# Will this change to a Trainium2 kernel pass its check?

The kernel runs 4 model parts in a row (lintf, samvit, mingru, tinystar) on the 8 cores of one Trainium2 chip. It is written with Tile and Bass and kept as a source tree under src/, which a build step joins into one file. The check builds it, runs it in the instruction-level simulator with the race detector on, and compares the outputs with a reference. The source before the change passes.

## The change

~~~diff
--- a/src/common/env.py
+++ b/src/common/env.py
@@ -12,6 +12,7 @@
     stream: Any = None
     shared: Any = None
     vectors_used: int = 0
+    split: Any = None
     y0: Any = None
     y1: Any = None
     y2: Any = None
--- a/src/common/exchange.py
+++ b/src/common/exchange.py
@@ -23,6 +23,13 @@
         inc = self.cc.remote_dma_broadcast_einops(dst, src, remote_sem=sem, repeat=pattern)
         self.cc.wait_inc(sem, inc, acquire=[dst])
         return self.cc.last_trigger
+    def gather_from(self, senders, dst_of, src, dst):
+        sem, last = self.slots.pop(0), None
+        for arm in self.env.tc.SwitchCoreId([POOL], n=ARMS):
+            me = rank_of(arm)
+            for r in range(CORES) if me in senders else ():
+                self.cc.remote_dma(dst_of(me), src, remote_sem=sem, **route(arm, (me + r) % CORES))
+            self.cc.wait_inc(sem, sum(engines_to(arm, me, r) for r in senders), acquire=[dst])
     def scatter_all(self, dst, src, pattern):
         sem = self.slots.pop(0)
         inc = self.cc.remote_dma_broadcast_einops(dst, src, remote_sem=sem, rearrange=pattern)
--- a/src/common/mm.py
+++ b/src/common/mm.py
@@ -1,3 +1,4 @@
+from src.common.types import ALU
 def contract(env, out, steps, opened=False, last=True):
     done = []
     for i, (lhs, rhs) in enumerate(steps):
@@ -9,6 +10,15 @@
     env.nc.tensor.matmul(
         out, lhsT=env.const.ident[0:n, 0:n], rhs=x, start=False, stop=late, skip_group_check=late
     )
+def split_rows(env, tenant, tag, ps, first, width):
+    nc, (rows, n) = env.nc, ps.shape
+    key = tenant.name + tag
+    if first == 0:
+        env.split[key] = [tenant.tile(f"{tag}_{part}", [rows, width]) for part in ("hi", "lo")]
+    hi, lo = (tile[:, first : first + n] for tile in env.split[key])
+    nc.scalar.copy(out=hi, in_=ps)
+    nc.vector.tensor_tensor(out=lo, in0=ps, in1=hi, op=ALU.subtract)
+    return env.split[key]
 def columns_of(env, ps, weight, moving, first=0, halves=1):
     blocks, kt = ps.shape[1], weight.shape[1]
     for i in range(blocks):
--- a/src/lintf/mlp.py
+++ b/src/lintf/mlp.py
@@ -1,34 +1,36 @@
-from src.common.mm import columns_of, contract
+from src.common.mm import add_rows, columns_of, contract, split_rows
 from src.common.norms import layer_norm
 from src.common.turn import normed_columns
-from src.common.types import ACT, ALU, F32, P
+from src.common.types import ACT, P
 from src.lintf import config as c
 def open_banks(env, plan):
     plan.ps_up = [env.arena.bank(bank, [P, c.CHUNK, c.ROWS]) for bank in c.BANKS["up"]]
     plan.ps_y = env.arena.bank(c.BANKS["y"], [c.ROWS, c.D])
-    plan.vec.open_rows(plan.ps_y[:], "b_mdown")
     for j, ps in enumerate(plan.ps_up):
         plan.vec.open_columns(ps[:], "b_mup", j * c.CHUNK)
+    plan.vec.open_rows(plan.ps_y[:], "b_mdown")
 def normed(env, plan):
     xn = layer_norm(env, plan.t, "m", [(0, plan.ps_o[:])], c.EPS, c.D)
-    plan.x1 = plan.t.tile("x1", [c.ROWS, c.D], F32)
-    open_banks(env, plan)
     plan.hm = plan.t.tile("hm", [P, c.KT, c.ROWS])
     normed_columns(
         env, c.BANKS["turn_m"], xn, lambda k: plan.hm[:, k, :], plan.vec, "g_m", "b_m", c.KT, runs=True
     )
-    env.nc.scalar.copy(out=plan.x1[:], in_=plan.ps_o[:])
+    open_banks(env, plan)
+    plan.x1 = split_rows(env, plan.t, "x1", plan.ps_o[:], 0, c.D)
 def mlp(env, plan):
     nc = env.nc
     hid = plan.t.tile("hid", [P, c.HT, c.ROWS])
     def down(j):
         steps = [(hid[:, j * c.CHUNK + i, :], plan.down[j][:, i, :]) for i in range(c.CHUNK)]
         contract(env, plan.ps_y[:], steps, opened=True, last=j == len(plan.down) - 1)
+    for part in plan.x1:
+        add_rows(env, plan.ps_y[:], part[:])
     for j, ps in enumerate(plan.ps_up):
         columns_of(env, ps, plan.up, lambda k: plan.hm[:, k, :], first=j * c.CHUNK)
         nc.scalar.activation(out=hid[:, j * c.CHUNK : (j + 1) * c.CHUNK, :], in_=ps[:], func=ACT.Gelu_apprx_tanh)
         if j:
             down(j - 1)
     down(len(plan.ps_up) - 1)
-    nc.vector.tensor_tensor(out=env.y0[:], in0=plan.ps_y[:], in1=plan.x1[:], op=ALU.add)
+def round_out(env, plan):
+    env.nc.scalar.copy(out=env.y0[:], in_=plan.ps_y[:])
 
--- a/src/lintf/qkv.py
+++ b/src/lintf/qkv.py
@@ -24,10 +24,10 @@
     contract(env, plan.ps_v[:], [(plan.h[:, k, :], w["w_v"][:, k, :]) for k in range(c.KT)], opened=True)
     plan.k = t.tile("k", [c.ROWS, c.D])
     plan.low, plan.exp = t.tile("low", [P, c.D]), t.tile("exp", [P, c.D])
+    env.nc.scalar.copy(out=plan.v[:, :, 0 : c.E], in_=plan.ps_v[:].rearrange("p (h e) -> p h e", e=c.E))
     for a in (0, c.D // 2):
         half = slice(a, a + c.D // 2)
         elu_plus_one(env, plan.k[:, half], plan.ps_k[:, half], plan.low[:, half], plan.exp[:, half])
-    env.nc.scalar.copy(out=plan.v[:, :, 0 : c.E], in_=plan.ps_v[:].rearrange("p (h e) -> p h e", e=c.E))
 def queries(env, plan):
     columns_of(env, plan.ps_q, plan.weights["w_q"], lambda k: plan.h[:, k, :])
     plan.q = plan.t.tile("q", [P, c.KT, c.ROWS])
--- a/src/mingru/config.py
+++ b/src/mingru/config.py
@@ -13,5 +13,5 @@
     PREFIX + "b_u": (ALL,), PREFIX + "b_f": (ALL,),
 }
 VECTORS = dict(rows=("b_u", "b_f", "b_o"), runs=(("g_a", 1), ("g_m", 1)))
-BANKS = dict(vec=3, turn_a=(3, 0), f=4, u=5, y=6, o=7, turn_m=(2, 3), gate=(4, 0), up=(5, 1), down=6)
+BANKS = dict(vec=3, turn_a=(3, 7), f=4, u=5, y=6, o=7, turn_m=(2, 3), gate=(4, 0), up=(5, 1), down=6)
 
--- a/src/mingru/gates.py
+++ b/src/mingru/gates.py
@@ -4,15 +4,18 @@
 from src.common.turn import normed_columns
 from src.common.types import ACT, ALU, F32, P
 from src.mingru import config as c
-def share_rows(env, plan):
-    xn = rms_norm(env, plan.t, "a", env.y1[:, 0 : c.D], c.EPS)
+def share_rows(env, plan, x):
+    xn = rms_norm(env, plan.t, "a", x, c.EPS)
     own = plan.t.tile("h_own", [P, c.KT, c.BLOCK])
     normed_columns(env, c.BANKS["turn_a"], xn, lambda k: own[:, k, :], plan.vec, "g_a", None, c.KT, runs=True)
     plan.h = env.shared["mg_h"]
-    sent = env.ex.gather_all(plan.h[:], own[:].rearrange("p k t -> p (k t)"), "R p f -> S p R f")
+    sent = env.ex.gather_from(
+        range(c.BLOCKS), lambda r: plan.h[:, r, :], own[:].rearrange("p k t -> p (k t)"), plan.h[:]
+    )
+    return sent
+def hand_rows(env, plan):
     plan.x = env.shared["mg_x"]
     env.ex.hand_rows(plan.x, env.y1[:, 0 : c.D], lambda r: r * c.BLOCK if r < c.BLOCKS else c.ROWS, c.BLOCK, c.PARTS)
-    return sent
 def gates(env, plan):
     nc, t = env.nc, plan.t
     half = t.tile("half", [P, 1], F32)
--- a/src/mingru/mlp.py
+++ b/src/mingru/mlp.py
@@ -1,5 +1,5 @@
 from src.common.act import twice_silu
-from src.common.mm import add_rows, contract
+from src.common.mm import add_rows, contract, split_rows
 from src.common.norms import rms_norm
 from src.common.turn import normed_columns
 from src.common.types import ALU, F32, P
@@ -16,8 +16,7 @@
     xn = rms_norm(env, t, "m", plan.ps_o[:], c.EPS)
     h = t.tile("hm", [P, c.KT, c.SLOT])
     normed_columns(env, c.BANKS["turn_m"], xn, lambda k: h[:, k, :], plan.vec, "g_m", None, c.KT, runs=True)
-    plan.x1 = t.tile("x1", [c.SLOT, c.D], F32)
-    nc.scalar.copy(out=plan.x1[:], in_=plan.ps_o[:])
+    plan.x1 = split_rows(env, t, "x1", plan.ps_o[:], 0, c.D)
     hid = t.tile("hid", [P, c.HT, c.SLOT])
     shape = [P, c.GROUP, c.SLOT]
     for j in range(c.HT // c.GROUP):
@@ -35,9 +34,13 @@
             out=hid[:, j * c.GROUP : (j + 1) * c.GROUP, :], in0=twice[:], scalar=0.5, in1=both[1][:],
             op0=ALU.mult, op1=ALU.mult,
         )
-    y = env.arena.bank(c.BANKS["down"], [c.SLOT, c.D])
-    contract(env, y[:], [(hid[:, m, :], plan.down[m // c.GROUP][:, m % c.GROUP, :]) for m in range(c.HT)])
-    nc.vector.tensor_tensor(out=env.y2[:], in0=y[:], in1=plan.x1[:], op=ALU.add)
+    y = plan.ps_y = env.arena.bank(c.BANKS["down"], [c.SLOT, c.D])
+    for i, part in enumerate(plan.x1):
+        ident = env.const.ident[0 : c.SLOT, 0 : c.SLOT]
+        nc.tensor.matmul(y[:], lhsT=ident, rhs=part[:], start=i == 0, stop=False)
+    contract(env, y[:], [(hid[:, m, :], plan.down[m // c.GROUP][:, m % c.GROUP, :]) for m in range(c.HT)], opened=True)
+def round_out(env, plan):
+    env.nc.scalar.copy(out=env.y2[:], in_=plan.ps_y[:])
 def send_out(env, plan):
     rows = env.shared["mg_out"]
     pieces = [
--- a/src/samvit/mlp.py
+++ b/src/samvit/mlp.py
@@ -1,7 +1,7 @@
-from src.common.mm import add_rows, columns_of, contract
+from src.common.mm import add_rows, columns_of, contract, split_rows
 from src.common.norms import layer_norm
 from src.common.turn import normed_columns
-from src.common.types import ACT, ALU, F32, P
+from src.common.types import ACT, P
 from src.samvit import config as c
 OWN, OTHER = slice(0, c.ROWS), slice(c.ROWS, 2 * c.ROWS)
 def open_pair_sums(env, plan, banks, bias):
@@ -31,9 +31,8 @@
     plan.hm = env.shared["sv_hm"]
     last = normed_columns(env, c.BANKS["turn_m"], xn, lambda k: plan.hm[:, 0, k, :], plan.vec, "g_m", "b_m", c.KT)
     env.ex.swap([(plan.hm[:, 1, :, :], plan.hm[:, 0, :, :])])
-    plan.x1 = plan.t.tile("x1", [c.ROWS, c.D], F32)
     for first, ps in parts:
-        env.nc.scalar.copy(out=plan.x1[:, first : first + ps.shape[1]], in_=ps)
+        plan.x1 = split_rows(env, plan.t, "x1", ps, first, c.D)
     return last
 def open_banks(env, plan):
     plan.ps_up = [env.arena.bank(bank, [P, c.CHUNK, P]) for bank in c.BANKS["up"]]
@@ -48,13 +47,16 @@
         nc.scalar.activation(out=hid[:, j * c.CHUNK : (j + 1) * c.CHUNK, :], in_=ps[:], func=ACT.Gelu_apprx_tanh)
     def steps(a, z):
         return [(hid[:, m, :], plan.down[m // c.CHUNK][:, m % c.CHUNK, a:z]) for m in range(c.HT)]
-    last = send_sums(env, plan, plan.ps_y, "y", steps)
-    plan.own = t.tile("own", [c.ROWS, c.D], F32)
     for ps, (a, z) in zip(plan.ps_y, c.WIDE):
-        nc.vector.tensor_tensor(out=plan.own[:, a:z], in0=ps[OWN, :], in1=plan.x1[:, a:z], op=ALU.add)
-    return last
+        for part in plan.x1:
+            add_rows(env, ps[OWN, :], part[:, a:z])
+    return send_sums(env, plan, plan.ps_y, "y", steps)
 def finish(env, plan):
-    env.nc.vector.tensor_tensor(out=env.y1[:], in0=plan.own[:], in1=plan.got[:], op=ALU.add)
+    for ps, (a, z) in zip(plan.ps_y, c.WIDE):
+        add_rows(env, ps[OWN, :], plan.got[:, a:z], late=True)
+def round_out(env, plan):
+    for ps, (a, z) in zip(plan.ps_y, c.WIDE):
+        env.nc.vector.tensor_copy(out=env.y1[:, a:z], in_=ps[OWN, :])
 def send_out(env, plan):
     rows = env.shared["sv_out"]
     env.ex.to_root("sv", [(lambda r: rows[r * c.ROWS : (r + 1) * c.ROWS, :], env.y1[:])])
--- a/src/samvit/qkv.py
+++ b/src/samvit/qkv.py
@@ -12,8 +12,8 @@
     vec.open_columns(plan.ps_k[:], "b_k")
     vec.open_columns(plan.ps_q[:], "b_q")
     vec.open_rows(plan.ps_v[:], "b_v")
-def normed(env, plan):
-    xn = layer_norm(env, plan.t, "a", [(0, env.y0[0 : c.ROWS, :])], c.EPS, c.SRC, c.STATS, c.REPEAT)
+def normed(env, plan, x):
+    xn = layer_norm(env, plan.t, "a", [(0, x)], c.EPS, c.SRC, c.STATS, c.REPEAT)
     plan.h = env.shared["sv_ha"]
     last = normed_columns(
         env, c.BANKS["turn_a"], xn, lambda k: plan.h[:, 0, k, :], plan.vec, "g_a", "b_a", 4, again=((4, 0), (5, 1))
--- a/src/schedule.py
+++ b/src/schedule.py
@@ -55,6 +55,7 @@
     env.y2 = h.keep("y2", [mg.SLOT, mg.D])
 def run(env):
     hand_over(env)
+    env.split = {}
     with by_hand(env), env.tc.collective(replica_groups=GROUP, shared_outs=env.shared.remote(), sems=SLOTS) as cc:
         env.ex = Exchange(env, cc)
         env.stream = Stream(env, 8)
@@ -67,97 +68,106 @@
     a.load_x(env)
     stream.run(a.first.loads)
     a.vec.clear()
-    up = a.up_loads(env)
-    stream.run(a.attention_loads(env) + up[:1])
+    stream.run(a.attention_loads(env))
     env.const = Consts(env, ts.ROWS)
     a.clear(env)
     load_table(env, ACT.Exp)
     for p in (b, d):
         p.vec.clear()
-    warm(env, 6, 10)
+    warm(env, 6, 8)
     a.first.widen()
+    lf_qkv.normed(env, a)
     lf_qkv.open_banks(env, a)
-    lf_qkv.normed(env, a)
     lf_qkv.keys_values(env, a)
     lf_state.part(env, a)
     sent = lf_state.share(env, a)
-    stream.run(up[1:] + a.down_loads(env), after=sent)
+    stream.run(a.up_loads(env) + a.down_loads(env), after=sent)
     b.load_bias(env)
     stream.run(b.vec.loads + b.attention_loads(env))
     env.const.later(env)
     lf_qkv.queries(env, a)
     lf_mix.open_bank(env, a)
+    warm(env, 6, 12)
     lf_state.total(env, a)
     lf_mix.mix(env, a)
     lf_mix.project(env, a)
     load_table(env, ACT.Gelu_apprx_tanh)
     a.vec.widen()
+    warm(env, 6, 8)
     lf_mlp.normed(env, a)
     lf_mlp.mlp(env, a)
-    b.vec.turn(sv.BANKS["vec"])
 def samvit(env, a, b, d):
     stream, g = env.stream, Mingru(env)
     g.vec.clear()
-    sv_qkv.open_banks(env, b)
-    last = sv_qkv.normed(env, b)
-    stream.run(b.up_loads(env), after=last)
+    b.vec.turn(sv.BANKS["vec"])
+    last = sv_qkv.normed(env, b, a.ps_y[0 : sv.ROWS, :])
+    lf_mlp.round_out(env, a)
+    stream.run(b.up_loads(env) + (down := b.down_loads(env))[:4], after=last)
     load_table(env, ACT.Exp)
     lf_out.send_out(env, a)
+    sv_qkv.open_banks(env, b)
     sv_attn.open_scores(env, b)
+    warm(env, 3, 6)
     sv_qkv.heads(env, b)
     sv_attn.scores(env, b)
     sv_attn.weights(env, b)
     sv_mlp.open_projection(env, b)
     sv_attn.mix(env, b)
     last = sv_mlp.project(env, b)
-    down = b.down_loads(env)
-    stream.run(down[:3], after=last)
+    stream.run(down[4:], after=last)
     load_table(env, ACT.Gelu_apprx_tanh)
     last = sv_mlp.share_normed(env, b)
-    stream.run(down[3:] + g.loads(env), after=last)
+    stream.run(g.loads(env) + d.cache_loads(env, "k_past"), after=last)
     sv_mlp.open_banks(env, b)
+    warm(env, 3, 8)
     last = sv_mlp.mlp(env, b)
-    stream.run(d.vec.loads + d.cache_loads(env, "k_past"), after=last)
+    mlp = g.mlp_loads(env)
+    stream.run(d.vec.loads + mlp[:1], after=last)
     sv_mlp.finish(env, b)
-    mingru(env, b, g, d)
-def mingru(env, b, g, d):
+    mingru(env, b, g, d, mlp)
+def mingru(env, b, g, d, mlp):
     stream = env.stream
     g.vec.turn(mg.BANKS["vec"])
     g.vec.widen()
-    sent = mg_gates.share_rows(env, g)
-    mlp = g.mlp_loads(env)
-    stream.run(mlp[:1], after=sent)
+    last = mg_gates.share_rows(env, g, b.ps_y[0][0 : mg.BLOCK, :])
+    sv_mlp.round_out(env, b)
+    stream.run(mlp[1:3], after=last)
+    mg_gates.hand_rows(env, g)
     sv_mlp.send_out(env, b)
+    warm(env, 2, 10)
     mg_gates.gates(env, g)
     sent = mg_gates.recur(env, g)
     d.place_weights(env)
-    stream.run(mlp[1:], after=sent)
-    stream.run(d.loads(env, ("w_k", "w_v", "w_q")) + d.cache_loads(env, "v_past") + d.loads(env, ("w_o", "w_up", "w_down")))
+    stream.run(mlp[3:], after=sent)
+    stream.run(d.loads(env, ("w_q", "w_k", "w_v")) + d.cache_loads(env, "v_past") + d.loads(env, ("w_o", "w_up", "w_down")))
     d.vec.turn(ts.BANKS["vec"])
     d.vec.widen()
     ts_cache.turn_keys(env, d, range(ts.DUOS))
     mg_mlp.open_projection(env, g)
     mg_mlp.project(env, g)
+    warm(env, 0, 8)
     mg_mlp.mlp(env, g)
     tinystar(env, g, d)
 def tinystar(env, g, d):
-    ts_qkv.open_banks(env, d)
-    ts_qkv.normed(env, d)
+    ts_qkv.normed(env, d, g.ps_y[0 : ts.ROWS, :])
+    mg_mlp.round_out(env, g)
     load_table(env, ACT.Exp)
     mg_mlp.send_out(env, g)
+    ts_qkv.open_banks(env, d)
+    ts_qkv.queries(env, d)
     ts_qkv.new_entries(env, d)
-    ts_qkv.queries(env, d)
     ts_cache.order_values(env, d)
     ts_attn.scores(env, d)
     ts_attn.weights(env, d)
+    ts_mlp.open_projection(env, d)
     ts_attn.mix(env, d)
-    ts_mlp.open_projection(env, d)
     ts_mlp.project(env, d)
     load_table(env, ACT.Gelu_apprx_tanh)
     ts_mlp.share_normed(env, d)
     ts_mlp.open_banks(env, d)
     for store in (lf_out.store, sv_mlp.store, mg_mlp.store):
         store(env)
+    warm(env, 0, 8)
     ts_mlp.mlp(env, d)
     ts_mlp.finish(env, d)
     ts_mlp.send_out(env, d)
--- a/src/tinystar/attn.py
+++ b/src/tinystar/attn.py
@@ -14,12 +14,15 @@
 def weights(env, plan):
     nc, t = env.nc, plan.t
     plan.pt = t.tile("pt", [P, c.CHUNKS, c.DUOS * c.LANES])
-    for i, (ps, (first, n)) in enumerate(zip(plan.s, SETS)):
+    parts = []
+    for i, (ps, (_, n)) in enumerate(zip(plan.s, SETS)):
         rows = n * c.LANES
         low = t.tile(f"low{i}", [rows, 1], F32)
         nc.vector.tensor_reduce(out=low[:], in_=ps[:], axis=FREE, op=ALU.max, negate=True)
         p, total = t.tile(f"p{i}", [rows, c.KEYS]), t.tile(f"total{i}", [rows, 1], F32)
         nc.scalar.activation(out=p[:], in_=ps[:], func=ACT.Exp, bias=low[:], accum_out=total[:])
+        parts.append((p, total, rows))
+    for i, ((p, total, rows), (first, n)) in enumerate(zip(parts, SETS)):
         nc.vector.reciprocal(out=total[:], in_=total[:])
         nc.vector.tensor_scalar(out=p[:], in0=p[:], scalar1=total[:], scalar2=None, op0=ALU.mult)
         turned = env.arena.bank(c.BANKS["pt"][i], [P, c.CHUNKS, rows], BF16)
--- a/src/tinystar/qkv.py
+++ b/src/tinystar/qkv.py
@@ -9,8 +9,7 @@
     plan.ps_q = [env.arena.bank(bank, [c.ROWS, z - a]) for bank, (a, z) in zip(c.BANKS["q"], c.WIDE)]
     for ps, (a, _) in zip(plan.ps_q, c.WIDE):
         vec.open_rows(ps[:], "b_q", a)
-def normed(env, plan):
-    x = env.y2[0 : c.ROWS, :]
+def normed(env, plan, x):
     parts = [(0, x), (c.SRC, x[:, 0 : c.D - c.SRC])]
     xn = layer_norm(env, plan.t, "a", parts, c.EPS, c.D, c.STATS, c.REPEAT)
     plan.h = plan.t.tile("h", [P, c.KT, c.ROWS])
~~~

## Review

The diff rewrites src/schedule.py so that PSUM banks of one stage are read after the next stage begins, and adds warm calls on fixed banks. The first question is how the current schedule orders the stages and where the bank helper comes from.

~~~text
$ cat -n src/schedule.py | sed -n '1,80p'
1	from src.common.consts import Consts
2	from src.common.exchange import GROUP, Exchange
3	from src.common.handover import Handover
4	from src.common.mm import warm
5	from src.common.order import by_hand, load_table
6	from src.common.stream import Stream
7	from src.common.types import ACT, P
8	from src.lintf import config as lf
9	from src.lintf import mix as lf_mix
10	from src.lintf import mlp as lf_mlp
11	from src.lintf import out as lf_out
12	from src.lintf import qkv as lf_qkv
13	from src.lintf import state as lf_state
14	from src.lintf.plan import Plan as Lintf
15	from src.mingru import config as mg
16	from src.mingru import gates as mg_gates
17	from src.mingru import mlp as mg_mlp
18	from src.mingru.plan import Plan as Mingru
19	from src.samvit import attn as sv_attn
20	from src.samvit import config as sv
21	from src.samvit import mlp as sv_mlp
22	from src.samvit import qkv as sv_qkv
23	from src.samvit.plan import Plan as Samvit
24	from src.tinystar import attn as ts_attn
25	from src.tinystar import cache as ts_cache
26	from src.tinystar import config as ts
27	from src.tinystar import mlp as ts_mlp
28	from src.tinystar import qkv as ts_qkv
29	from src.tinystar.plan import Plan as Tinystar
30	SLOTS = 15
31	def shards():
32	    return {**lf.SHARDS, **sv.SHARDS, **mg.SHARDS, **ts.SHARDS}
33	def hand_over(env):
34	    h = env.shared = Handover(env)
35	    h.receive("lf_parts", [P, 8, lf.STATE])
36	    h.receive("sv_ha", [P, 2, sv.KT, sv.ROWS])
37	    h.receive("sv_o", [sv.ROWS, sv.D])
38	    h.receive("sv_hm", [P, 2, sv.KT, sv.ROWS])
39	    h.receive("sv_y", [sv.ROWS, sv.D])
40	    h.receive("mg_h", [P, 8, mg.KT * mg.BLOCK])
41	    h.receive("mg_x", [mg.SLOT, mg.D], clear=True)
42	    h.receive("mg_g", [P, 8, mg.SLOT])
43	    h.receive("ts_h", [P, 8, ts.KT * ts.ROWS])
44	    h.receive("ts_parts", [ts.TOTAL, ts.D])
45	    h.receive("ts_out", [ts.TOTAL, ts.D])
46	    h.receive_dram("lf_out", [lf.POSITIONS, lf.D])
47	    h.receive_dram("sv_out", [sv.POSITIONS, sv.D])
48	    h.receive_dram("mg_out", [mg.ROWS, mg.D])
49	    h.keep("sv_bias", [P, sv.HEADS, 2, sv.ROWS])
50	    h.keep("sv_q", [P, sv.PAIRS, 2, sv.WINDOW], clear=True)
51	    h.keep("mg_slots", [P, 8, mg.SLOT], clear=True)
52	    h.keep("ts_q", [P, ts.DUOS, ts.LANES], clear=True)
53	    env.y0 = h.keep("y0", [lf.ROWS, lf.D])
54	    env.y1 = h.keep("y1", [sv.ROWS, sv.D])
55	    env.y2 = h.keep("y2", [mg.SLOT, mg.D])
56	def run(env):
57	    hand_over(env)
58	    with by_hand(env), env.tc.collective(replica_groups=GROUP, shared_outs=env.shared.remote(), sems=SLOTS) as cc:
59	        env.ex = Exchange(env, cc)
60	        env.stream = Stream(env, 8)
61	        a, b, d = Lintf(env), Samvit(env), Tinystar(env)
62	        lintf(env, a, b, d)
63	        samvit(env, a, b, d)
64	def lintf(env, a, b, d):
65	    stream = env.stream
66	    a.first.clear()
67	    a.load_x(env)
68	    stream.run(a.first.loads)
69	    a.vec.clear()
70	    up = a.up_loads(env)
71	    stream.run(a.attention_loads(env) + up[:1])
72	    env.const = Consts(env, ts.ROWS)
73	    a.clear(env)
74	    load_table(env, ACT.Exp)
75	    for p in (b, d):
76	        p.vec.clear()
77	    warm(env, 6, 10)
78	    a.first.widen()
79	    lf_qkv.open_banks(env, a)
80	    lf_qkv.normed(env, a)
~~~

Lines 33-63 show the shared buffers and one collective; they do not show the bank placing. The new rows of src/schedule.py read a.ps_y, b.ps_y and g.ps_y after a stage ends, so bank numbers decide. The question is which banks each configuration names and where every bank is taken.

~~~text
$ grep -rnE 'BANKS =|bank\(|^    (vec|turn|q|k|v|up|down|y|s|o|pt)[a-z_]*=|BANKS\[|^(ROWS|SLOT|BLOCK|D|WIDE|BLOCKS|PARTS|POSITIONS)\b.*=' src
src/tinystar/config.py:3:ROWS, TOTAL = 12, 96
src/tinystar/config.py:14:WIDE = ((0, 512), (512, 768))
src/tinystar/config.py:22:BANKS = dict(
src/tinystar/config.py:23:    vec=3, cache=(3, 7), turn_a=(2, 7), q=(3, 4), new=5, turn_q=6, s=(0, 2), pt=(4, 5), mix=7, o=(0, 1), turn_m=(2, 7),
src/tinystar/config.py:24:    up=3, part=(4, 5), y=(6, 0),
src/tinystar/mlp.py:7:    plan.ps_o = [env.arena.bank(bank, [c.ROWS, z - a]) for bank, (a, z) in zip(c.BANKS["o"], c.WIDE)]
src/tinystar/mlp.py:16:    plan.ps_up = env.arena.bank(c.BANKS["up"], [P, c.HT, c.TOTAL])
src/tinystar/mlp.py:22:    normed_columns(env, c.BANKS["turn_m"], xn, lambda k: own[:, k, :], plan.vec, "g_m", "b_m", c.KT, runs=True)
src/tinystar/mlp.py:39:        ps = env.arena.bank(c.BANKS["part"][i], [c.TOTAL, z - a])
src/tinystar/mlp.py:46:    plan.ps_y = [env.arena.bank(bank, [c.ROWS, z - a]) for bank, (a, z) in zip(c.BANKS["y"], c.WIDE)]
src/tinystar/attn.py:7:    for (first, n), bank in zip(SETS, c.BANKS["s"]):
src/tinystar/attn.py:8:        ps = env.arena.bank(bank, [n * c.LANES, c.KEYS])
src/tinystar/attn.py:25:        turned = env.arena.bank(c.BANKS["pt"][i], [P, c.CHUNKS, rows], BF16)
src/tinystar/attn.py:36:    ps = env.arena.bank(c.BANKS["mix"], [P, c.DUOS, c.LANES])
src/tinystar/cache.py:6:        ps = env.arena.bank(c.BANKS["cache"][duo % 2], [P, c.PAST], BF16)
src/tinystar/qkv.py:8:    plan.ps_new = env.arena.bank(c.BANKS["new"], [P, 2 * P])
src/tinystar/qkv.py:9:    plan.ps_q = [env.arena.bank(bank, [c.ROWS, z - a]) for bank, (a, z) in zip(c.BANKS["q"], c.WIDE)]
src/tinystar/qkv.py:18:        env, c.BANKS["turn_a"], xn, lambda k: plan.h[:, k, :], plan.vec, "g_a", "b_a", c.KT, runs=True
src/tinystar/qkv.py:42:    ps = env.arena.bank(c.BANKS["turn_q"], [P, c.HEADS, c.ROWS], BF16)
src/samvit/config.py:3:POSITIONS, ROWS, WINDOW = 512, 64, 128
src/samvit/config.py:13:WIDE = ((0, 512), (512, 768))
src/samvit/config.py:20:BANKS = dict(
src/samvit/config.py:21:    vec=0, turn_a=(0, 7), k=1, v=2, q=4, s=(5, 6), pt=(7, 0), mix=1, o=(2, 3), turn_m=(7, 0), up=(4, 5, 6), y=(1, 0),
src/samvit/mlp.py:8:    out = [env.arena.bank(bank, [P, z - a]) for bank, (a, z) in zip(banks, c.WIDE)]
src/samvit/mlp.py:20:    plan.ps_o = open_pair_sums(env, plan, c.BANKS["o"], "b_o")
src/samvit/mlp.py:32:    last = normed_columns(env, c.BANKS["turn_m"], xn, lambda k: plan.hm[:, 0, k, :], plan.vec, "g_m", "b_m", c.KT)
src/samvit/mlp.py:39:    plan.ps_up = [env.arena.bank(bank, [P, c.CHUNK, P]) for bank in c.BANKS["up"]]
src/samvit/mlp.py:42:    plan.ps_y = open_pair_sums(env, plan, c.BANKS["y"], "b_down")
src/samvit/attn.py:7:    for j, bank in enumerate(c.BANKS["s"]):
src/samvit/attn.py:8:        ps = env.arena.bank(bank, [c.WINDOW, c.HALF, c.WINDOW])
src/samvit/attn.py:25:    for j, bank in enumerate(c.BANKS["pt"]):
src/samvit/attn.py:28:        turned = env.arena.bank(bank, [P, c.HALF, P], BF16)
src/samvit/attn.py:37:    ps = env.arena.bank(c.BANKS["mix"], [P, c.PAIRS, c.WINDOW])
src/samvit/qkv.py:10:    plan.ps_k, plan.ps_q = (env.arena.bank(b[n], [P, c.PAIRS, c.WINDOW]) for n in ("k", "q"))
src/samvit/qkv.py:11:    plan.ps_v = env.arena.bank(b["v"], [c.WINDOW, c.HEADS * c.E])
src/samvit/qkv.py:19:        env, c.BANKS["turn_a"], xn, lambda k: plan.h[:, 0, k, :], plan.vec, "g_a", "b_a", 4, again=((4, 0), (5, 1))
src/schedule.py:89:    lf_mix.open_bank(env, a)
src/schedule.py:97:    b.vec.turn(sv.BANKS["vec"])
src/schedule.py:125:    g.vec.turn(mg.BANKS["vec"])
src/schedule.py:136:    d.vec.turn(ts.BANKS["vec"])
(77 lines in all)
~~~

The list breaks off before the last of its 77 lines. The mingru BANKS line stands in the diff, the lintf banks are not shown yet; samvit has y=(1, 0), vec=0, turn_a=(0, 7) and tinystar turn_a=(2, 7). The banks come from env.arena.bank; the question is how src/common/arena.py places and retires a bank.

~~~text
$ cat -n src/common/arena.py | sed -n '1,80p'
1	from src.common.types import BF16, F32, P, size_of
2	KB = 1024
3	BANK = 2 * KB
4	BANKS = 8
5	ALIGN = 32
6	LIMIT = 207 * KB
7	SIZES = (
8	    ("const", 3 * KB),
9	    ("vectors", 3 * KB),
10	    ("work", 24 * KB),
11	    ("shared", 30 * KB),
12	    ("cache", 26912),
13	    ("weights_a", 48 * KB),
14	    ("weights_b", 72 * KB),
15	)
16	def _zones():
17	    zones, at = {}, 0
18	    for name, size in SIZES:
19	        zones[name] = (at, size)
20	        at += size
21	    assert at <= LIMIT, at
22	    return zones
23	ZONES = _zones()
24	def bytes_of(shape, dtype):
25	    n = size_of(dtype)
26	    for extent in shape[1:]:
27	        n *= extent
28	    return n
29	class Tenant:
30	    def __init__(self, arena, zone, name):
31	        self.arena, self.zone, self.name = arena, zone, name
32	        self.start, self.size = ZONES[zone]
33	        self.used = 0
34	    def tile(self, name, shape, dtype=BF16):
35	        at = self.used
36	        self.used += -(-bytes_of(shape, dtype) // ALIGN) * ALIGN
37	        assert self.used <= self.size, f"{self.zone}: {self.name}.{name} ends at {self.used} of {self.size}"
38	        return self.arena.sbuf.tile(list(shape), dtype, name=f"{self.name}_{name}", offset=self.start + at)
39	class Arena:
40	    def __init__(self, sbuf, psum):
41	        self.sbuf, self.psum = sbuf, psum
42	        self._serial = 0
43	    def tenant(self, zone, name):
44	        return Tenant(self, zone, name)
45	    def bank(self, first, shape, dtype=F32):
46	        assert shape[0] <= P and first * BANK + bytes_of(shape, dtype) <= BANKS * BANK, (first, shape)
47	        self._serial += 1
48	        return self.psum.tile(list(shape), dtype, name=f"bank{first}_{self._serial}", offset=first * BANK)
~~~

src/samvit/config.py lines 20-21 gave the samvit banks. The tiles are turned through normed_columns, named in the diff from src/common/turn.py. The question is in which order that helper takes its banks, transposes and drains them.

~~~text
$ cat -n src/common/turn.py | sed -n '1,60p'
1	from src.common.types import ACT, ALU, BF16, P
2	def turn_blocks(env, bank, src, blocks):
3	    nc, rows = env.nc, src.shape[0]
4	    ps = env.arena.bank(bank, [P, blocks, rows], BF16)
5	    for k in range(blocks):
6	        nc.tensor.transpose(ps[:, k, :], src[:, k * P : (k + 1) * P], env.const.ident[0:rows, 0:rows])
7	    return ps
8	def scaled_out(env, out, ps, gain, bias=None, on_act=False):
9	    nc = env.nc
10	    if on_act:
11	        return nc.scalar.activation(
12	            out=out, in_=ps, func=ACT.Identity, scale=gain, bias=0.0 if bias is None else bias
13	        )
14	    if bias is None:
15	        return nc.vector.tensor_scalar(out=out, in0=ps, scalar1=gain, scalar2=None, op0=ALU.mult)
16	    return nc.vector.tensor_scalar(out=out, in0=ps, scalar1=gain, scalar2=bias, op0=ALU.mult, op1=ALU.add)
17	def normed_columns(env, banks, xn, out_of, vec, gain, bias, blocks, again=(), runs=False):
18	    nc, rows, last = env.nc, xn.shape[0], None
19	    n = -(-blocks // 2)
20	    ps = [env.arena.bank(b, [P, n, rows], BF16) for b in banks]
21	    for k in range(blocks):
22	        cols = slice(k, blocks * P, blocks) if runs else slice(k * P, (k + 1) * P)
23	        nc.tensor.transpose(ps[k % 2][:, k // 2, :], xn[:, cols], env.const.ident[0:rows, 0:rows])
24	    for k, j in [(k, k) for k in range(blocks)] + list(again):
25	        b = None if bias is None else vec.col(bias, k)
26	        last = scaled_out(env, out_of(k), ps[j % 2][:, j // 2, :], vec.col(gain, k), b, on_act=j % 2 == 1)
27	    return last
~~~

bank() at src/common/arena.py lines 45-48 makes a fresh named PSUM tile at a fixed offset and releases nothing itself; normed_columns fills both banks and then drains them at src/common/turn.py lines 20-26. The new gather_from shows no return statement. The question is what its siblings and hand_rows return, and how slots and routes are counted.

~~~text
$ cat -n src/common/exchange.py | sed -n '1,80p'
1	from concourse.libnrt import PhysicalAddress, get_dma_mask_from_physical, logical_to_physical_core_id
2	from src.common.types import CORES, POOL, SP
3	GROUP = [list(range(CORES))]
4	ARMS = 256
5	def rank_of(arm):
6	    return arm.logical % CORES
7	def route(arm, rank):
8	    phys = logical_to_physical_core_id(arm.logical - rank_of(arm) + rank, arm.node_id_4, trn_type="TRN2")
9	    pa = PhysicalAddress.from_phys(phys)
10	    return dict(pid=pa.pnc, routing_id=pa.rid, dma_engine_mask=get_dma_mask_from_physical(arm.pa.phys, phys))
11	def engines_to(arm, rank, sender):
12	    base = arm.logical - rank_of(arm)
13	    a, b = (logical_to_physical_core_id(base + r, arm.node_id_4, trn_type="TRN2") for r in (sender, rank))
14	    return bin(get_dma_mask_from_physical(a, b)).count("1")
15	class Exchange:
16	    def __init__(self, env, cc):
17	        self.env, self.cc, self.slots, self.pending = env, cc, list(cc.sems), {}
18	    def arms(self, engines):
19	        for arm in self.env.tc.SwitchCoreId(engines, n=ARMS):
20	            yield rank_of(arm)
21	    def gather_all(self, dst, src, pattern):
22	        sem = self.slots.pop(0)
23	        inc = self.cc.remote_dma_broadcast_einops(dst, src, remote_sem=sem, repeat=pattern)
24	        self.cc.wait_inc(sem, inc, acquire=[dst])
25	        return self.cc.last_trigger
26	    def scatter_all(self, dst, src, pattern):
27	        sem = self.slots.pop(0)
28	        inc = self.cc.remote_dma_broadcast_einops(dst, src, remote_sem=sem, rearrange=pattern)
29	        self.cc.wait_inc(sem, inc, acquire=[dst])
30	        return self.cc.last_trigger
31	    def swap(self, pairs):
32	        sem = self.slots.pop(0)
33	        for arm in self.env.tc.SwitchCoreId([POOL], n=ARMS):
34	            to = route(arm, rank_of(arm) ^ 1)
35	            for dst, src in pairs:
36	                self.cc.remote_dma(dst, src, remote_sem=sem, **to)
37	        self.cc.wait_inc(sem, 16 * len(pairs), acquire=[dst for dst, _ in pairs])
38	    def to_root(self, key, pieces):
39	        sem = self.slots.pop(0)
40	        for arm in self.env.tc.SwitchCoreId([POOL], n=ARMS):
41	            for dst_of, src in pieces:
42	                self.cc.remote_dma(dst_of(rank_of(arm)), src, remote_sem=sem, **route(arm, 0))
43	        self.pending[key] = (sem, len(pieces))
44	    def at_root(self, key, rows, out):
45	        sem, n = self.pending.pop(key)
46	        for arm in self.env.tc.SwitchCoreId([POOL, SP], n=ARMS):
47	            if rank_of(arm) == 0:
48	                self.cc.wait_inc(sem, n * sum(engines_to(arm, 0, r) for r in range(CORES)), acquire=[rows])
49	                self.env.nc.sync.dma_start(out=out, in_=rows)
50	    def hand_rows(self, dst, src, first_of, rows, parts):
51	        sem = self.slots.pop(0)
52	        def pieces(sender, owner):
53	            for first, n, at in parts:
54	                lo = max(first + n * owner, first_of(sender))
55	                hi = min(first + n * (owner + 1), first_of(sender) + rows)
56	                if lo < hi:
57	                    yield lo - first_of(sender), at + lo - first - n * owner, hi - lo
58	        for arm in self.env.tc.SwitchCoreId([POOL], n=ARMS):
59	            me = rank_of(arm)
60	            for owner in range(CORES):
61	                for a, b, n in pieces(me, owner):
62	                    self.cc.remote_dma(
63	                        dst[b : b + n, :], src[a : a + n, :], remote_sem=sem, **route(arm, owner)
64	                    )
65	            got = sum(engines_to(arm, me, r) for r in range(CORES) for _ in pieces(r, me))
66	            self.cc.wait_inc(sem, got, acquire=[dst[:]])
~~~

gather_all returns cc.last_trigger at src/common/exchange.py line 25; the new gather_from ends without a return, so share_rows gives None. hand_rows shows the same per-core wait shape at lines 58-66, and slots are popped one per exchange. The question is what Stream.run, called in the diff, orders when after is None.

~~~text
$ cat -n src/common/stream.py | sed -n '1,60p'
1	from src.common.arena import KB, bytes_of
2	from src.common.order import follow
3	SMALL = 48 * KB
4	RUN = 1536
5	class Stream:
6	    def __init__(self, env, ring):
7	        self.env, self.n, self.sections = env, 0, 0
8	        self.ring = [env.tc.alloc_semaphore(f"stream{i}") for i in range(ring)]
9	    def run(self, loads, after=None):
10	        nc, tc = self.env.nc, self.env.tc
11	        done, counts, small, together = {}, [0] * len(self.ring), 0, []
12	        vectors = tc.alloc_semaphore(f"vectors{self.sections}")
13	        self.sections += 1
14	        with tc.tile_critical(done=done) as section:
15	            for tile, dst, src in loads:
16	                if dst.shape[0] * bytes_of(dst.shape, dst.dtype) < SMALL:
17	                    nc.sync.dma_start(out=dst, in_=src).then_inc(vectors, 16)
18	                    small += 16
19	                    together.append(tile)
20	                    continue
21	                slot = self.n % len(self.ring)
22	                if counts[slot]:
23	                    nc.sync.wait_ge(self.ring[slot], counts[slot])
24	                nc.sync.dma_start(out=dst, in_=src, max_dma_last_dim=RUN).then_inc(self.ring[slot], 16)
25	                counts[slot] += 16
26	                done.setdefault((self.ring[slot], counts[slot]), []).append(tile)
27	                self.n += 1
28	            if small:
29	                done[(vectors, small)] = together
30	        if after is not None:
31	            follow(self.env, section, after)
32	def by_rows(weight):
33	    return weight.rearrange("(k p) n -> p k n", p=128)
34	def by_runs(weight):
35	    return weight.rearrange("(p k) n -> p k n", p=128)
36	def pieces(tile, src, count=1):
37	    kt = tile.shape[1]
38	    step = -(-kt // count)
39	    parts = [slice(k, min(k + step, kt)) for k in range(0, kt, step)]
40	    return [(tile[:], tile[:, k, :], src[:, k, :]) for k in parts]
~~~

With after=None run adds no follow edge (src/common/stream.py lines 30-31). The larger risk is that the diff moves samvit down_loads ahead of the attention reads. The question is in which zone and in which order the samvit plan places its weight tiles.

~~~text
$ grep -rnE 'tenant\(|_loads\(|\.weights|def |tile\(|return|for .* in |KT|c\.D' src/samvit/plan.py
7:    def __init__(self, env):
8:        self.w = env.arena.tenant("weights_b", "sv")
9:        self.t = env.arena.tenant("work", "sv")
11:        own = [P, c.KT, c.HEADS * c.E]
12:        self.weights = {name: self.w.tile(name, own) for name in ("w_k", "w_v", "w_q")}
13:        self.weights["w_o"] = self.w.tile("w_o", [P, c.PAIRS, c.D])
14:        self.up = self.w.tile("up", [P, c.KT, c.HID])
15:        self.down = [self.w.tile(f"down{j}", [P, c.CHUNK, c.D]) for j in range(c.CHUNKS)]
17:    def attention_loads(self, env):
19:        for name, tile in self.weights.items():
21:        return out
22:    def up_loads(self, env):
23:        return pieces(self.up, by_rows(whole(env.ins[c.PREFIX + "w_up"])), 6)
24:    def down_loads(self, env):
26:        for j, tile in enumerate(self.down):
28:        return out
29:    def load_bias(self, env):
31:        def load(a, b, shift):
37:        for a in (0, 1):
39:        for rank in env.ex.arms([SP]):
40:            for a in (0, 1):
~~~

Within samvit the weights, up and down tiles are laid one after another in one weights_b tenant (src/samvit/plan.py lines 12-15), so earlier down loads meet no samvit attention weight. The question is which other plans hold weights_a, weights_b, cache and work, and what banks mingru uses.

~~~text
$ grep -rnE 'tenant\(|BANKS = dict|^def warm|up=\(?[0-9]|self\.(up|down|cache|k_past|v_past|weights|gates|mlp)[a-z_]* ?=|vec=|def (turn|widen|clear|open_rows|open_columns)|^(ROWS|SLOT|BLOCKS?|PARTS)|^[A-Z, ]*BLOCK|def follow' src
src/tinystar/config.py:3:ROWS, TOTAL = 12, 96
src/tinystar/config.py:22:BANKS = dict(
src/tinystar/config.py:23:    vec=3, cache=(3, 7), turn_a=(2, 7), q=(3, 4), new=5, turn_q=6, s=(0, 2), pt=(4, 5), mix=7, o=(0, 1), turn_m=(2, 7),
src/tinystar/config.py:24:    up=3, part=(4, 5), y=(6, 0),
src/tinystar/plan.py:7:        cache = env.arena.tenant("cache", "ts")
src/tinystar/plan.py:8:        self.t = env.arena.tenant("work", "ts")
src/tinystar/plan.py:16:        tile = env.arena.tenant("weights_b", "ts").tile
src/tinystar/plan.py:17:        self.weights = {"w_k": tile("w_k", [P, c.KT, 2, c.E]), "w_v": tile("w_v", [P, c.KT, c.E])}
src/tinystar/cache.py:3:def turn_keys(env, plan, duos):
src/tinystar/cache.py:15:    plan.v = env.arena.tenant("cache", "ts_v").tile("v", [P, c.MAIN, c.ROWS, c.E])
src/samvit/config.py:20:BANKS = dict(
src/samvit/config.py:21:    vec=0, turn_a=(0, 7), k=1, v=2, q=4, s=(5, 6), pt=(7, 0), mix=1, o=(2, 3), turn_m=(7, 0), up=(4, 5, 6), y=(1, 0),
src/samvit/plan.py:8:        self.w = env.arena.tenant("weights_b", "sv")
src/samvit/plan.py:9:        self.t = env.arena.tenant("work", "sv")
src/samvit/plan.py:12:        self.weights = {name: self.w.tile(name, own) for name in ("w_k", "w_v", "w_q")}
src/samvit/plan.py:14:        self.up = self.w.tile("up", [P, c.KT, c.HID])
src/samvit/plan.py:15:        self.down = [self.w.tile(f"down{j}", [P, c.CHUNK, c.D]) for j in range(c.CHUNKS)]
src/schedule.py:30:SLOTS = 15
src/common/mm.py:19:def warm(env, bank, n, width=512):
src/common/turn.py:2:def turn_blocks(env, bank, src, blocks):
src/common/handover.py:4:        self.env, self.t, self.got, self.own = env, env.arena.tenant("shared", "sh"), {}, {}
src/common/arena.py:43:    def tenant(self, zone, name):
src/common/order.py:9:def follow(env, later, earlier):
src/common/consts.py:6:        t = env.arena.tenant("const", "const")
src/common/vectors.py:5:        t = env.arena.tenant("vectors", prefix + str(env.vectors_used))
src/common/vectors.py:31:    def clear(self):
src/common/vectors.py:33:    def turn(self, bank):
src/common/vectors.py:38:    def widen(self):
src/common/vectors.py:43:    def open_columns(self, out, name, first=0):
src/common/vectors.py:48:    def open_rows(self, out, name, first=0, half=False):
src/mingru/config.py:3:ROWS, BLOCK, BLOCKS = 320, 64, 5
src/mingru/config.py:8:PARTS = ((FIRST_NEXT, NEXT, 0), (0, REST, REST_AT))
src/mingru/config.py:16:BANKS = dict(vec=3, turn_a=(3, 0), f=4, u=5, y=6, o=7, turn_m=(2, 3), gate=(4, 0), up=(5, 1), down=6)
src/mingru/plan.py:7:        self.w = env.arena.tenant("weights_a", "mg")
src/mingru/plan.py:8:        self.t = env.arena.tenant("work", "mg")
src/mingru/plan.py:10:        self.weights = {name: self.w.tile(name, [P, c.KT, P]) for name in ("w_f", "w_u", "w_y")}
src/mingru/plan.py:12:        self.gate, self.up = (self.w.tile(name, [P, c.KT, c.HID]) for name in ("gate", "up"))
src/mingru/plan.py:13:        self.down = [self.w.tile(f"down{j}", [P, c.GROUP, c.D]) for j in range(c.HT // c.GROUP)]
src/lintf/config.py:3:ROWS = 128
src/lintf/config.py:13:BANKS = dict(
(48 lines in all)
~~~

mingru sends BLOCK=64 rows from BLOCKS=5 cores (src/mingru/config.py line 3), with bank 3 for vec. Open hazards: mg_h slots 5 to 7 unwritten; samvit y banks 1 and 0 against turn_a (old 0, new 7); lintf banks; warm on live banks; residual adds after stop. The question is which mg_h slots and banks src/mingru/gates.py reads.

~~~text
$ cat -n src/mingru/gates.py | sed -n '1,75p'
1	from src.common.act import twice_silu
2	from src.common.mm import contract
3	from src.common.norms import rms_norm
4	from src.common.turn import normed_columns
5	from src.common.types import ACT, ALU, F32, P
6	from src.mingru import config as c
7	def share_rows(env, plan):
8	    xn = rms_norm(env, plan.t, "a", env.y1[:, 0 : c.D], c.EPS)
9	    own = plan.t.tile("h_own", [P, c.KT, c.BLOCK])
10	    normed_columns(env, c.BANKS["turn_a"], xn, lambda k: own[:, k, :], plan.vec, "g_a", None, c.KT, runs=True)
11	    plan.h = env.shared["mg_h"]
12	    sent = env.ex.gather_all(plan.h[:], own[:].rearrange("p k t -> p (k t)"), "R p f -> S p R f")
13	    plan.x = env.shared["mg_x"]
14	    env.ex.hand_rows(plan.x, env.y1[:, 0 : c.D], lambda r: r * c.BLOCK if r < c.BLOCKS else c.ROWS, c.BLOCK, c.PARTS)
15	    return sent
16	def gates(env, plan):
17	    nc, t = env.nc, plan.t
18	    half = t.tile("half", [P, 1], F32)
19	    nc.vector.tensor_scalar(
20	        out=half[:], in0=plan.vec.col("b_f"), scalar1=c.SHIFT, scalar2=0.5, op0=ALU.add, op1=ALU.mult
21	    )
22	    ps = {}
23	    for name in ("f", "u", "y"):
24	        ps[name] = env.arena.bank(c.BANKS[name], [P, c.ROWS])
25	        steps = [
26	            (plan.weights["w_" + name][:, k, :], plan.h[:, 0 : c.BLOCKS, k * c.BLOCK : (k + 1) * c.BLOCK])
27	            for k in range(c.KT)
28	        ]
29	        contract(env, ps[name][:].rearrange("p (b t) -> p b t", b=c.BLOCKS), steps)
30	    row = [P, c.ROWS]
31	    turn, plan.keep, lose, plan.feed = (t.tile(name, row, F32) for name in ("turn", "keep", "lose", "feed"))
32	    nc.scalar.activation(out=turn[:], in_=ps["f"][:], func=ACT.Tanh, bias=half[:], scale=0.5)
33	    nc.vector.tensor_scalar(out=lose[:], in0=turn[:], scalar1=-0.5, scalar2=0.5, op0=ALU.mult, op1=ALU.add)
34	    nc.vector.tensor_scalar(out=plan.keep[:], in0=turn[:], scalar1=0.5, scalar2=0.5, op0=ALU.mult, op1=ALU.add)
35	    nc.vector.scalar_tensor_tensor(
36	        out=plan.feed[:], in0=ps["u"][:], scalar=plan.vec.col("b_u"), in1=lose[:], op0=ALU.add, op1=ALU.mult
37	    )
38	    plan.side = t.tile("side", row, F32)
39	    plan.trail = t.tile("trail", row, F32)
40	    nc.vector.tensor_tensor_scan(
41	        out=plan.trail[:], data0=plan.keep[:], data1=plan.feed[:], initial=0.0, op0=ALU.mult, op1=ALU.add
42	    )
43	    twice_silu(env, plan.side[:], ps["y"][:], t.tile("gate", row, F32)[:])
44	def recur(env, plan):
45	    slots = env.shared["mg_slots"]
46	    for first, n, at in c.PARTS:
47	        rows = slice(first, first + 8 * n)
48	        env.nc.vector.scalar_tensor_tensor(
49	            out=slots[:, :, at : at + n], in0=plan.trail[:, rows].rearrange("p (s n) -> p s n", n=n), scalar=0.5,
50	            in1=plan.side[:, rows].rearrange("p (s n) -> p s n", n=n), op0=ALU.mult, op1=ALU.mult,
51	        )
52	    plan.g = env.shared["mg_g"]
53	    return env.ex.scatter_all(plan.g[:], slots[:], "R p S f -> S p R f")
~~~

gates reads mg_h only in slots 0 to BLOCKS-1 (line 26), which the five senders write, on banks f=4, u=5, y=6. Banks 1 and 0 stay free of turn_a=(3, 7). The question is the lintf bank list, its up and y banks, and the row widths D and SRC which decide the views of ps_y passed as x.

~~~text
$ grep -rnE '^[A-Z_, ]*\bD\b.*= |^SRC|^[A-Z_, ]*(SRC|STATS|REPEAT|CHUNK|GROUP|SLOT)[A-Z_, ]* = |^    ([a-z_]+=\(?[0-9, ]+\)?,? ?){2,}|skip_group_check|def add_rows|tenant\("weights|arena.tenant\("cache|start=|bank\(.*"(z|y|up|vec|s|kv)' src
src/tinystar/config.py:4:SRC, D, KT = 512, 768, 6
src/tinystar/config.py:7:PAST, MAIN, CHUNKS, REST = 704, 5, 6, 64
src/tinystar/config.py:13:STATS, REPEAT = ((0, 0, 256), (0, 256, 512)), 0
src/tinystar/config.py:23:    vec=3, cache=(3, 7), turn_a=(2, 7), q=(3, 4), new=5, turn_q=6, s=(0, 2), pt=(4, 5), mix=7, o=(0, 1), turn_m=(2, 7),
src/tinystar/config.py:24:    up=3, part=(4, 5), y=(6, 0),
src/tinystar/mlp.py:16:    plan.ps_up = env.arena.bank(c.BANKS["up"], [P, c.HT, c.TOTAL])
src/tinystar/mlp.py:46:    plan.ps_y = [env.arena.bank(bank, [c.ROWS, z - a]) for bank, (a, z) in zip(c.BANKS["y"], c.WIDE)]
src/tinystar/plan.py:7:        cache = env.arena.tenant("cache", "ts")
src/tinystar/plan.py:16:        tile = env.arena.tenant("weights_b", "ts").tile
src/tinystar/cache.py:15:    plan.v = env.arena.tenant("cache", "ts_v").tile("v", [P, c.MAIN, c.ROWS, c.E])
src/samvit/config.py:4:SRC, D, KT = 512, 768, 6
src/samvit/config.py:9:HID, HT, CHUNK, CHUNKS = 1536, 12, 4, 3
src/samvit/config.py:12:STATS, REPEAT = ((0, 0, 256), (0, 256, 512)), 0
src/samvit/config.py:21:    vec=0, turn_a=(0, 7), k=1, v=2, q=4, s=(5, 6), pt=(7, 0), mix=1, o=(2, 3), turn_m=(7, 0), up=(4, 5, 6), y=(1, 0),
src/samvit/mlp.py:39:    plan.ps_up = [env.arena.bank(bank, [P, c.CHUNK, P]) for bank in c.BANKS["up"]]
src/samvit/plan.py:8:        self.w = env.arena.tenant("weights_b", "sv")
src/schedule.py:30:SLOTS = 15
src/common/mm.py:5:        done.append(env.nc.tensor.matmul(out, lhsT=lhs, rhs=rhs, start=start, stop=stop))
src/common/mm.py:7:def add_rows(env, out, x, late=False):
src/common/mm.py:10:        out, lhsT=env.const.ident[0:n, 0:n], rhs=x, start=False, stop=late, skip_group_check=late
src/common/mm.py:24:        env.nc.tensor.matmul(ps[:].rearrange("p (a b) -> p a b", b=128), lhsT=ident[:], rhs=rhs, start=True, stop=True)
src/common/vectors.py:36:        self.env.nc.tensor.matmul(ps[:], lhsT=self.blocks[:], rhs=ident, start=True, stop=True)
src/common/vectors.py:47:        self.env.nc.tensor.matmul(out, lhsT=self.blocks[:], rhs=spread, start=True, stop=False)
src/common/vectors.py:55:                start=a == 0, stop=False,
src/common/exchange.py:3:GROUP = [list(range(CORES))]
src/common/norms.py:2:STATS = 6
src/mingru/config.py:4:D, KT = 512, 4
src/mingru/config.py:7:REST_AT, SLOT = 32, 60
src/mingru/config.py:9:HID, HT, GROUP = 1536, 12, 6
src/mingru/plan.py:7:        self.w = env.arena.tenant("weights_a", "mg")
src/build.py:13:SRC = Path(__file__).resolve().parent
src/lintf/config.py:4:D, KT = 512, 4
src/lintf/config.py:7:HID, HT, CHUNK = 2048, 16, 4
src/lintf/config.py:14:    vec=7, turn_a=(0, 4), k=1, q=2, v=3, state=(4, 5), total=6, num=7, den=0, turn_x=(2, 3), o=1, turn_m=(0, 7),
src/lintf/config.py:15:    up=(2, 3, 4, 5), y=6,
src/lintf/mlp.py:7:    plan.ps_up = [env.arena.bank(bank, [P, c.CHUNK, c.ROWS]) for bank in c.BANKS["up"]]
src/lintf/mlp.py:8:    plan.ps_y = env.arena.bank(c.BANKS["y"], [c.ROWS, c.D])
src/lintf/state.py:11:        ps = env.arena.bank(c.BANKS["state"][j], [P, 2, 2 * (c.E + 1)])
src/lintf/plan.py:7:        self.w = env.arena.tenant("weights_a", "lf")
~~~

lintf has y=6, turn_m=(0, 7), total=6; samvit turn_a=(0, 7) and vec=0 miss bank 6, and s=(5, 6) opens after round_out in the diff. Lintf, mingru, samvit SRC and tinystar SRC share 512. The question is how src/samvit/mlp.py opens, closes, sends and re-adds its pair sums, and which tiles the sends use.

~~~text
$ cat -n src/samvit/mlp.py | sed -n '1,66p'
1	from src.common.mm import add_rows, columns_of, contract
2	from src.common.norms import layer_norm
3	from src.common.turn import normed_columns
4	from src.common.types import ACT, ALU, F32, P
5	from src.samvit import config as c
6	OWN, OTHER = slice(0, c.ROWS), slice(c.ROWS, 2 * c.ROWS)
7	def open_pair_sums(env, plan, banks, bias):
8	    out = [env.arena.bank(bank, [P, z - a]) for bank, (a, z) in zip(banks, c.WIDE)]
9	    for ps, (a, _) in zip(out, c.WIDE):
10	        plan.vec.open_rows(ps[:], bias, a, half=True)
11	    return out
12	def send_sums(env, plan, sums, name, steps_of):
13	    sent, plan.got = plan.t.tile("sent_" + name, [P, c.D]), env.shared["sv_" + name]
14	    for i, (ps, (a, z)) in enumerate(zip(sums, c.WIDE)):
15	        contract(env, ps[:], steps_of(a, z), opened=True)
16	        last = (env.nc.vector.tensor_copy if i else env.nc.scalar.copy)(out=sent[OTHER, a:z], in_=ps[OTHER, :])
17	    env.ex.swap([(plan.got[:], sent[OTHER, :])])
18	    return last
19	def open_projection(env, plan):
20	    plan.ps_o = open_pair_sums(env, plan, c.BANKS["o"], "b_o")
21	    for ps, (a, z) in zip(plan.ps_o, c.WIDE):
22	        add_rows(env, ps[OWN, :], env.y0[OWN, a % c.SRC : a % c.SRC + z - a])
23	def project(env, plan):
24	    w = plan.weights["w_o"]
25	    return send_sums(env, plan, plan.ps_o, "o", lambda a, z: [(plan.mixed[:, k, :], w[:, k, a:z]) for k in range(c.PAIRS)])
26	def share_normed(env, plan):
27	    for ps, (a, z) in zip(plan.ps_o, c.WIDE):
28	        add_rows(env, ps[OWN, :], plan.got[:, a:z], late=True)
29	    parts = [(a, ps[OWN, :]) for ps, (a, _) in zip(plan.ps_o, c.WIDE)]
30	    xn = layer_norm(env, plan.t, "m", parts, c.EPS, c.D)
31	    plan.hm = env.shared["sv_hm"]
32	    last = normed_columns(env, c.BANKS["turn_m"], xn, lambda k: plan.hm[:, 0, k, :], plan.vec, "g_m", "b_m", c.KT)
33	    env.ex.swap([(plan.hm[:, 1, :, :], plan.hm[:, 0, :, :])])
34	    plan.x1 = plan.t.tile("x1", [c.ROWS, c.D], F32)
35	    for first, ps in parts:
36	        env.nc.scalar.copy(out=plan.x1[:, first : first + ps.shape[1]], in_=ps)
37	    return last
38	def open_banks(env, plan):
39	    plan.ps_up = [env.arena.bank(bank, [P, c.CHUNK, P]) for bank in c.BANKS["up"]]
40	    for j, ps in enumerate(plan.ps_up):
41	        plan.vec.open_columns(ps[:], "b_up", j * c.CHUNK)
42	    plan.ps_y = open_pair_sums(env, plan, c.BANKS["y"], "b_down")
43	def mlp(env, plan):
44	    nc, t = env.nc, plan.t
45	    hid = t.tile("hid", [P, c.HT, P])
46	    for j, ps in enumerate(plan.ps_up):
47	        columns_of(env, ps, plan.up, lambda k: plan.hm[:, :, k, :], first=j * c.CHUNK, halves=2)
48	        nc.scalar.activation(out=hid[:, j * c.CHUNK : (j + 1) * c.CHUNK, :], in_=ps[:], func=ACT.Gelu_apprx_tanh)
49	    def steps(a, z):
50	        return [(hid[:, m, :], plan.down[m // c.CHUNK][:, m % c.CHUNK, a:z]) for m in range(c.HT)]
51	    last = send_sums(env, plan, plan.ps_y, "y", steps)
52	    plan.own = t.tile("own", [c.ROWS, c.D], F32)
53	    for ps, (a, z) in zip(plan.ps_y, c.WIDE):
54	        nc.vector.tensor_tensor(out=plan.own[:, a:z], in0=ps[OWN, :], in1=plan.x1[:, a:z], op=ALU.add)
55	    return last
56	def finish(env, plan):
57	    env.nc.vector.tensor_tensor(out=env.y1[:], in0=plan.own[:], in1=plan.got[:], op=ALU.add)
58	def send_out(env, plan):
59	    rows = env.shared["sv_out"]
60	    env.ex.to_root("sv", [(lambda r: rows[r * c.ROWS : (r + 1) * c.ROWS, :], env.y1[:])])
61	def store(env):
62	    env.ex.at_root("sv", env.shared["sv_out"][:, :], env.outs[1][:, :])
~~~

The samvit pair sums are opened at line 10, closed by contract at 15 and already extended late at line 28; the swap at line 17 sends rows OTHER of a bf16 tile, while the new residual adds go to rows OWN. Open is warm on bank 0 before ts_mlp.mlp, since tinystar has o=(0, 1), y=(6, 0). The question is when src/tinystar/mlp.py opens and last reads these.

~~~text
$ cat -n src/tinystar/mlp.py | sed -n '1,66p'
1	from src.common.mm import add_rows, contract
2	from src.common.norms import layer_norm
3	from src.common.turn import normed_columns
4	from src.common.types import ACT, ALU, F32, P
5	from src.tinystar import config as c
6	def open_projection(env, plan):
7	    plan.ps_o = [env.arena.bank(bank, [c.ROWS, z - a]) for bank, (a, z) in zip(c.BANKS["o"], c.WIDE)]
8	    for ps, (a, z) in zip(plan.ps_o, c.WIDE):
9	        plan.vec.open_rows(ps[:], "b_o", a)
10	        add_rows(env, ps[:], env.y2[0 : c.ROWS, a % c.SRC : a % c.SRC + z - a])
11	def project(env, plan):
12	    for ps, (a, z) in zip(plan.ps_o, c.WIDE):
13	        steps = [(plan.mixed[:, k, :], plan.weights["w_o"][:, k, a:z]) for k in range(c.KT)]
14	        contract(env, ps[:], steps, opened=True)
15	def open_banks(env, plan):
16	    plan.ps_up = env.arena.bank(c.BANKS["up"], [P, c.HT, c.TOTAL])
17	    plan.vec.open_columns(plan.ps_up[:], "b_up")
18	def share_normed(env, plan):
19	    parts = [(a, ps[:]) for ps, (a, _) in zip(plan.ps_o, c.WIDE)]
20	    xn = layer_norm(env, plan.t, "m", parts, c.EPS, c.D)
21	    own = plan.t.tile("hm", [P, c.KT, c.ROWS])
22	    normed_columns(env, c.BANKS["turn_m"], xn, lambda k: own[:, k, :], plan.vec, "g_m", "b_m", c.KT, runs=True)
23	    plan.hm = env.shared["ts_h"]
24	    env.ex.gather_all(plan.hm[:], own[:].rearrange("p k t -> p (k t)"), "R p f -> S p R f")
25	    plan.x1 = plan.t.tile("x1", [c.ROWS, c.D], F32)
26	    for first, ps in parts:
27	        env.nc.scalar.copy(out=plan.x1[:, first : first + ps.shape[1]], in_=ps)
28	def mlp(env, plan):
29	    nc, t, w, ps = env.nc, plan.t, plan.weights, plan.ps_up
30	    for m in range(c.HT):
31	        cols = slice(m * P, (m + 1) * P)
32	        out = ps[:, m, :].rearrange("p (r t) -> p r t", t=c.ROWS)
33	        steps = [(w["w_up"][:, k, cols], plan.hm[:, :, k * c.ROWS : (k + 1) * c.ROWS]) for k in range(c.KT)]
34	        contract(env, out, steps, opened=True, last=m == c.HT - 1)
35	    hid = t.tile("hid", [P, c.HT, c.TOTAL])
36	    nc.scalar.activation(out=hid[:], in_=ps[:], func=ACT.Gelu_apprx_tanh)
37	    part = t.tile("part", [c.TOTAL, c.D])
38	    for i, (a, z) in enumerate(c.WIDE):
39	        ps = env.arena.bank(c.BANKS["part"][i], [c.TOTAL, z - a])
40	        contract(env, ps[:], [(hid[:, m, :], w["w_down"][:, m, a:z]) for m in range(c.HT)])
41	        (nc.vector.tensor_copy if i else nc.scalar.copy)(out=part[:, a:z], in_=ps[:])
42	    plan.parts = env.shared["ts_parts"]
43	    env.ex.scatter_all(plan.parts[:], part[:], "R (S t) f -> S (R t) f")
44	def finish(env, plan):
45	    plan.y = plan.t.tile("y", [c.ROWS, c.D])
46	    plan.ps_y = [env.arena.bank(bank, [c.ROWS, z - a]) for bank, (a, z) in zip(c.BANKS["y"], c.WIDE)]
47	    for ps, (a, z) in zip(plan.ps_y, c.WIDE):
48	        plan.vec.open_rows(ps[:], "b_down", a)
49	    for ps, (a, z) in zip(plan.ps_y, c.WIDE):
50	        contract(env, ps[:], [(env.const.pick[:], plan.parts[:, a:z])], opened=True)
51	        env.nc.vector.tensor_tensor(out=plan.y[:, a:z], in0=ps[:], in1=plan.x1[:, a:z], op=ALU.add)
52	def send_out(env, plan):
53	    rows = env.shared["ts_out"]
54	    env.ex.to_root("ts", [(lambda r: rows[r * c.ROWS : (r + 1) * c.ROWS, :], plan.y[:])])
55	    env.ex.at_root("ts", rows[:], env.outs[3][:, :])
~~~

src/tinystar/mlp.py copies ps_o to x1 at lines 25-27 before open_banks, and bank 0 is next taken in finish at line 46, so warm on bank 0 between them meets no live sum. The remaining question is whether the full check agrees.

## Verdict

1. The change lets the next stage's norm read ps_y in PSUM and rounds it to y0, y1, y2 afterwards. Formerly the SBUF tile came first, so the bank could be reused.
2. Banks: lintf y=6 misses samvit vec=0 and turn_a=(0, 7); s=(5, 6) opens after round_out. Samvit y=(1, 0) misses mingru vec=3 and the new turn_a=(3, 7); the old bank 0 would have collided. Mingru down=6 misses tinystar turn_a=(2, 7), and queries with turn_q=6 follow round_out. The bank hazard is closed.
3. Warm: bank 3 in samvit lies before o opens and after x1 is split; bank 0 in tinystar lies between src/tinystar/mlp.py lines 25-27 and 46. The warm hazard is closed on those lines. The lintf calls on bank 6 precede y; that total is likely taken later than its warm.
4. gather_from writes slots 0 to 4; src/mingru/gates.py line 26 reads 0:BLOCKS, BLOCKS=5. The wait sums the masks of the same senders, as hand_rows does. It returns None, which drops a follow edge (src/common/stream.py line 30), likely harmless.
5. Values: hi plus lo keeps the residual nearly in float32; late adds follow src/samvit/mlp.py line 28. Two bf16 tiles take the bytes of one float32 tile.
6. Samvit down tiles do not overlap its attention weights (src/samvit/plan.py lines 12-15). Open: library release of h_own after a send, the lintf weight zone, and queue cycles from earlier loads; likely harmless.

Forecast: passes.

## The check

~~~text
tile_stack_lintf_samvit_mingru_tinystar.py: 38 modules, 1464 lines
Relative error of output 0 in the simulator: 2.725e-03
Relative error of output 1 in the simulator: 3.810e-03
Relative error of output 2 in the simulator: 4.899e-03
Relative error of output 3 in the simulator: 5.425e-03
1 passed
~~~

## What the pass rests on

The check passed with output errors up to 5.425e-03. Safety seems to rest on turn_a=(3, 7) in src/mingru/config.py, since bank 0 still holds the second part of b.ps_y until round_out. The question is how the library treats a new tile placed over one that is read later: block, refusal or a read of other bytes.

~~~text
$ grep -rnE 'potentially conflicting|overlap|waiting for tile slot|waiting for.*release|released' lib/concourse
(library or docs, not printed)
~~~

The hits in tile_rust.pyi lines 75, 101 and 941 and race_detector.pyi line 46 did not say how an overlaid tile is treated. The question is what the Tile stub says about a tile placed at a manual offset and about when the older tile is released.

~~~text
$ grep -rnE 'offset.*(release|tile|slot)|release.*(last|tile|slot|automat)|implicit|deadlock' lib/concourse/tile_rust.pyi
(nothing)
~~~

The stub lib/concourse/tile_rust.pyi holds no line of that pattern, so the treatment of an overlaid tile stays unanswered. The question, now to the documents, is what a pool tile at a manual offset does to an older tile whose reader comes later.

~~~text
$ grep -rnE 'deadlock|offset=.*(tile|release)|release[sd]?.*(older|previous|old tile|earlier|last)|still (read|live)|after (its|the) release' docs
(library or docs, not printed)
~~~

The grep pointed to docs/trainium-docs/programming-models/02-tile.md line 48: placed tiles may overlap and Tile adds waits on the first write. The question is what those lines say of a later read of the older tile, which likely decides whether turn_a on bank 0 fails.

~~~text
$ cat -n docs/trainium-docs/programming-models/02-tile.md | sed -n '46,64p'
(library or docs, not printed)
~~~

Line 48 of the Tile page says that the first write of a tile placed by offset is held back until every tile previously written to the same memory has been used for the last time; line 62, that the compile stops at a single instruction reading one tile while writing another over the same bytes. The question is whether turn_a back on bank 0 closes such a cycle with round_out.

turn_a=(3, 7) in src/mingru/config.py keeps bank 0 free, where b.ps_y[1] lies until round_out in src/samvit/mlp.py copies it on the vector engine. On bank 0, the odd transposes of normed_columns must wait for that copy as last use, while the copy stands behind the vector engine's column scaling, and likely behind shares of the same turn, in program order. The scaling of even columns needs bank 3, and of odd ones bank 0. The cycle should stop the build in Tile's scheduler.

~~~diff
--- a/src/mingru/config.py
+++ b/src/mingru/config.py
@@ -13,5 +13,5 @@
     PREFIX + "b_u": (ALL,), PREFIX + "b_f": (ALL,),
 }
 VECTORS = dict(rows=("b_u", "b_f", "b_o"), runs=(("g_a", 1), ("g_m", 1)))
-BANKS = dict(vec=3, turn_a=(3, 7), f=4, u=5, y=6, o=7, turn_m=(2, 3), gate=(4, 0), up=(5, 1), down=6)
+BANKS = dict(vec=3, turn_a=(3, 0), f=4, u=5, y=6, o=7, turn_m=(2, 3), gate=(4, 0), up=(5, 1), down=6)
 
~~~

Deadlock at the build is likely: Tile's scheduler should report a tile slot or release of bank 0 that waits on round_out, with the transposes of mingru turn_a waiting to start. No core should run.

~~~text
tile_stack_lintf_samvit_mingru_tinystar.py: 38 modules, 1464 lines
E   concourse.bass_interp.DeadlockException: Deadlock detected!
E   Tile bank0_48_3573 (needed by I-3575, InstMatmult from src/common/turn.py:23) is waiting for a slot of tag 'offset=0 bytes=2048 bufs=1 align_bytes=32' of pool 'banks' (bufs=1); all of that tag's slots are held by bank0_44_3160.
E   If the tiles on a line above must be live at the same time, raise bufs= for their tag or give some of them another tag.
E   If tiles on the same bytes must be live at the same time, give one of them other bytes, for example with offset= or a larger ring window.
Core 0 deadlocked waiting for tile slot bank0_48_3573 (space=PSUM, bytes=262144, tag=Some("offset=0 bytes=2048 bufs=1 align_bytes=32_banks_98")) in I-3575
(cores stuck: [0]; every core's waits and its program are in check.log)
1 failed
~~~

## Why

In the changed kernel b.ps_y[1] lies on bank 0 until sv_mlp.round_out, which follows share_rows. With turn_a=(3, 7) the mingru turn avoids that bank, and the check passed. With turn_a=(3, 0) alone, Tile's scheduler stopped the build: the matmult at src/common/turn.py:23 needed bank0_48_3573, while bank0_44_3160, likely b.ps_y[1], held the slot. The copy that ends its use is issued on the vector engine after the even column scalings, and the one for k=2 needs a transpose issued behind the blocked one. The runs do not isolate the change's other parts. In these runs, the mingru turn on bank 0 built where the last read of the samvit sums there was issued before it, and deadlocked where that read came after; bank 7 held there.

Read before the verdict: src/schedule.py:1-80, src/common/arena.py:1-80, src/common/turn.py:1-60, src/common/exchange.py:1-80, src/common/stream.py:1-60, src/mingru/gates.py:1-75, src/samvit/mlp.py:1-66, src/tinystar/mlp.py:1-66.
